# Will this change to a Trainium2 kernel pass its check?

The kernel runs 3 model parts in a row (retnet, t5enc, opt) on the 8 cores of one Trainium2 chip. It is written with Tile and Bass and kept as a source tree under src/, which a build step joins into one file. The check builds it, runs it in the instruction-level simulator with the race detector on, and compares the outputs with a reference. The source before the change passes.

## The change

~~~diff
--- a/src/opt/layer.py
+++ b/src/opt/layer.py
@@ -16,7 +16,6 @@
 from src.opt.qkv import qkv
 from src.opt.start import constants, prompt, vectors
 from src.opt.sums import combine, store
-SLOTS = {"sm": 3, "p": 4, "pt": 2, "yp": 2, "acc": 5, "s": 1, "t": 1, "lane": RINGS["sync"], "slow": SLOW}
 class Opt(Layer):
     def __init__(self, program, out, x, passed):
         super().__init__(program, "opt", out)
@@ -27,7 +26,8 @@
         self.vrows = vector_rows()
         self.weights = Weights(self)
         self.stream.offer("opt", all_loads(self, self.weights))
-        self.plan = Plan(SLOTS)
+        rings = {tag: ring.bufs for tag, ring in (*self.work.items(), *self.psum.items())}
+        self.plan = Plan({**rings, "s": 1, "lane": RINGS["sync"], "slow": SLOW})
         self.network = Network(self.plan)
         self.live = {}
         self.loaded = {}
--- a/src/retnet/config.py
+++ b/src/retnet/config.py
@@ -28,7 +28,7 @@
 """
 ORDER_LAST_MIX = "pv5 ln5 o2 gate5 r2 T5"
 ORDER_FFN = "O3 X2 U0 X3 O4 H0 U1 X4 O5 t1 X5 h1"
-ORDER_DOWN = "U2 U3 H2 U4 H3 U5 H4 D0 H5 R0 D1 R1 L0 D2 R2 D3 R3 D4 R4 D5 R5 L1"
+ORDER_DOWN = "U2 U3 H2 U4 H3 U5 H4 D0 H5 L0 R0 D1 R1 D2 R2 D3 R3 D4 R4 D5 R5"
 def input_shard_spec():
     by_column = dict.fromkeys(("w_q", "w_k", "w_v", "w_g", "w_o", "w_up", "w_down"), (None, EVERY))
     return {**by_column, "g_m": (EVERY,), "log_decay": (EVERY,)}
--- a/src/schedule.py
+++ b/src/schedule.py
@@ -8,7 +8,7 @@
 from src.t5enc.layer import T5Encoder
 BLOCKS = 6
 OPT_BLOCKS = 3
-UNDER_RETNET = ("g_a", "w_k"), ("w_q", "w_v")
+UNDER_RETNET = (("g_a", "w_kqv"),)
 UNDER_T5ENC = ("first_gb", "bias", "vrow", "own_gb"), ("q.0", "k.0", "v.0", "o.0")
 def run_all(tc, ins, outs):
     with ExitStack() as stack:
--- a/src/t5enc/loads.py
+++ b/src/t5enc/loads.py
@@ -5,9 +5,8 @@
 def all_loads(L):
     ins = L.ins
     loads = [Load("g_a", L.g_a, [(L.g_a[:], ins["g_a"][:].rearrange("(p j) -> p j", p=P))])]
-    for name, which in (("w_k", 1), ("w_q", 0), ("w_v", 2)):
-        src = ins[name][:, :].rearrange("(p j) n -> p j n", p=P)
-        loads.append(Load(name, L.main, [(L.w_qkv[which][:, :, :], src)], shared=True))
+    parts = [(L.w_qkv[which], ins[name][:, :].rearrange("(p j) n -> p j n", p=P)) for name, which in (("w_k", 1), ("w_q", 0), ("w_v", 2))]
+    loads.append(Load("w_kqv", L.main, parts))
     for h in range(HEADS):
         loads.append(Load(f"bias{h}", L.bias[h], [(L.bias[h][:], bass.AP(ins["pos_bias"], h * NB, [[1, P], [1, STRIP]]))]))
     loads.append(Load("g_m", L.g_m, [(L.g_m[:], ins["g_m"][:].rearrange("(m p) -> p m", p=P))]))
~~~

## Review

The change touches the Plan rings in src/opt/layer.py, ORDER_DOWN in src/retnet/config.py, UNDER_RETNET in src/schedule.py and the T5 weight loads. Which files make up src, so that the code behind each of these can be found?

~~~text
$ wc -l src/*
     1 src/NAME
   206 src/build.py
    56 src/common/arena.py
    22 src/common/constants.py
    20 src/common/evacuate.py
    44 src/common/exchange.py
    27 src/common/handover.py
    64 src/common/memory.py
     9 src/common/names.py
    31 src/common/norm.py
    17 src/common/order.py
    59 src/common/peers.py
    23 src/common/program.py
    48 src/common/section.py
    17 src/common/softmax.py
    64 src/common/stream.py
    25 src/common/tensor.py
    20 src/common/views.py
     9 src/main.py
    57 src/opt/attention.py
    27 src/opt/config.py
   105 src/opt/layer.py
    74 src/opt/loads.py
    52 src/opt/mlp.py
    44 src/opt/network.py
    37 src/opt/norm.py
    39 src/opt/plan.py
    99 src/opt/planner.py
    32 src/opt/qkv.py
    59 src/opt/ranks.py
    64 src/opt/start.py
    61 src/opt/sums.py
    47 src/retnet/attn.py
    34 src/retnet/config.py
    42 src/retnet/ffn.py
    69 src/retnet/layer.py
    40 src/retnet/loads.py
    61 src/retnet/plan.py
    32 src/retnet/proj.py
   142 src/retnet/startup.py
    33 src/retnet/stats.py
    43 src/schedule.py
    45 src/t5enc/attn.py
    42 src/t5enc/config.py
    87 src/t5enc/ffn.py
   108 src/t5enc/layer.py
    18 src/t5enc/loads.py
    48 src/t5enc/plan.py
    25 src/t5enc/qkv.py
    46 src/t5enc/start.py
    62 src/t5enc/wo.py
  2536 total
~~~

The listing gave the files of src, 2536 lines in total, with src/schedule.py at 43 lines. How does src/schedule.py use UNDER_RETNET and UNDER_T5ENC, and in which order do the three layers run?

~~~text
$ cat -n src/schedule.py | sed -n '1,43p'
1	from contextlib import ExitStack
2	from src.common.handover import Rows
3	from src.common.names import D, OWN
4	from src.common.program import Program
5	from src.opt.layer import Opt
6	from src.opt.start import standard_rows
7	from src.retnet.layer import Retnet
8	from src.t5enc.layer import T5Encoder
9	BLOCKS = 6
10	OPT_BLOCKS = 3
11	UNDER_RETNET = ("g_a", "w_k"), ("w_q", "w_v")
12	UNDER_T5ENC = ("first_gb", "bias", "vrow", "own_gb"), ("q.0", "k.0", "v.0", "o.0")
13	def run_all(tc, ins, outs):
14	    with ExitStack() as stack:
15	        program = Program(tc, ins, stack.enter_context)
16	        arena, stream = program.arena, program.stream
17	        rows_a = [t[:] for t in arena.strip("retnet+t5enc.rows").tiles("rows", BLOCKS, [D])]
18	        own_a = arena.whole("retnet+t5enc.own", [BLOCKS, OWN])
19	        passed = [arena.whole(f"t5enc+opt.pass_{half}", [BLOCKS // 2 * D]) for half in "ab"]
20	        rows_b = [tile[:, i * D:(i + 1) * D] for tile in passed for i in range(BLOCKS // 2)]
21	        to_t5enc = Rows(program, outs[0], rows_a, wide=BLOCKS)
22	        to_opt = Rows(program, outs[1], rows_b, wide=OPT_BLOCKS)
23	        retnet = Retnet(program, outs[0], to_t5enc, own_a)
24	        t5enc = T5Encoder(program, outs[1], rows_a, own_a, to_opt, passed)
25	        opt = Opt(program, outs[2], rows_b[:OPT_BLOCKS], passed[0])
26	        def ahead(layer, groups, under):
27	            return {"L": lambda n: [stream.start_all(f"{layer}.{name}", under.made) for name in groups[n]]}
28	        with tc.manual_schedule():
29	            retnet.start()
30	            program.rank(tc.nc.vector)
31	            retnet.attention()
32	            retnet.feed_forward(ahead("t5enc", UNDER_RETNET, retnet))
33	            program.rank(tc.nc.scalar)
34	            stream.start_all("t5enc.bias")
35	            t5enc.start()
36	            retnet.all_sent()
37	            for i in range(BLOCKS):
38	                to_t5enc.store(i)
39	            stream.start_all("t5enc.")
40	            t5enc.run({**ahead("opt", UNDER_T5ENC, t5enc), "Z": lambda c: standard_rows(opt, c)})
41	            opt.run()
42	        stream.check()
43	        program.exchange.check()
~~~

The listing gave src/common/stream.py at 64 lines, the likely home of the loads stream. How does it offer, place and issue a Load, and what do shared and the names of the loads decide?

~~~text
$ cat -n src/common/stream.py | sed -n '1,64p'
1	from src.common.order import wait_for
2	RINGS = {"sync": 8, "scalar": 3, "gpsimd": 2}
3	SLOW = 3
4	class Load:
5	    def __init__(self, name, tile, parts, queue="sync", shared=False):
6	        self.name, self.tile, self.parts, self.queue, self.shared = name, tile, parts, queue, shared
7	        self.count = 16 * len(parts)
8	    def issue(self, nc):
9	        return [getattr(nc, self.queue).dma_start(out=out, in_=in_() if callable(in_) else in_) for out, in_ in self.parts]
10	class Stream:
11	    def __init__(self, tc):
12	        self.tc, self.nc = tc, tc.nc
13	        self.sems = {q: [tc.alloc_semaphore(f"{q}_load{i}") for i in range(n)] for q, n in RINGS.items()}
14	        self.turn = dict.fromkeys(RINGS, 0)
15	        self.offered = {}
16	        self.slow = []
17	    def offer(self, layer, loads):
18	        for one in loads:
19	            self.offered[f"{layer}.{one.name}"] = one
20	    def next_sem(self, queue):
21	        self.turn[queue] += 1
22	        return self.sems[queue][(self.turn[queue] - 1) % RINGS[queue]]
23	    def start(self, name, after=(), slow=False):
24	        one = self.offered.pop(name)
25	        if one.shared:
26	            [started] = one.issue(self.nc)
27	        else:
28	            sem = self.next_sem(one.queue)
29	            with self.tc.tile_critical(name=name, done={(sem, one.count): [one.tile[:]]}) as section:
30	                for dma in one.issue(self.nc):
31	                    dma.then_inc(sem, 16)
32	            started = Started(section)
33	        if slow:
34	            after = [*after, *self.slow[-SLOW:][:len(self.slow) >= SLOW]]
35	            self.slow.append(started)
36	        wait_for(self.tc, started, after, "leave the DMA engines to others")
37	        return started
38	    def start_all(self, prefix, after=()):
39	        return [self.start(name, after) for name in [*self.offered] if name.startswith(prefix)]
40	    def check(self):
41	        assert not self.offered, f"never loaded: {[*self.offered]}"
42	class Started:
43	    def __init__(self, section):
44	        self.ins = section
45	class Section:
46	    def __init__(self, stream, done):
47	        self.stream, self.done = stream, done
48	        self.count = {}
49	        self.landed = {}
50	    def start(self, name):
51	        one = self.stream.offered.pop(name)
52	        sem = self.stream.next_sem(one.queue)
53	        before = self.count.get(sem, 0)
54	        if before:
55	            getattr(self.stream.nc, one.queue).wait_ge(sem, before)
56	        for dma in one.issue(self.stream.nc):
57	            dma.then_inc(sem, 16)
58	        self.count[sem] = before + one.count
59	        self.landed[name.split(".", 1)[1]] = sem, self.count[sem]
60	    def wait(self, engine, name):
61	        engine.wait_ge(*self.landed[name])
62	    def finish(self):
63	        for sem, count in self.count.items():
64	            self.done.setdefault((sem, count), [])
~~~

src/common/stream.py shows next_sem rotating eight sync semaphores. The listing gave src/t5enc/layer.py at 108 lines. How is main used there?

~~~text
$ cat -n src/t5enc/layer.py | sed -n '1,80p'
1	from src.common.exchange import Block, in_use
2	from src.common.order import run as run_order
3	from src.common.program import Layer
4	from src.common.section import Counter
5	from src.t5enc.attn import attend, normalize, scores, softmax, transpose_mix, transpose_p
6	from src.t5enc.config import ATTENTION, FEED_FORWARD, HAND_OVER, NF, NT, SSQ_GROUPS, START, XT_O
7	from src.t5enc.ffn import down, ffn_unit, ffn_up, send_hid, send_out, store_out
8	from src.t5enc.loads import all_loads
9	from src.t5enc.plan import place
10	from src.t5enc.qkv import project_qk, project_v
11	from src.t5enc.start import constants, late_constants, row_broadcast, row_stats, transpose_x
12	from src.t5enc.wo import (
13	    ffn_columns, ffn_row, ffn_row_on_pool, ffn_stats, mix_view, project_o, residual_t, send_xy, xy_view,
14	)
15	class T5Encoder(Layer):
16	    block: Block
17	    def __init__(self, program, out, x, own, rows, passed):
18	        super().__init__(program, "t5enc", out)
19	        self.x, self.xs, self.rows = x, own, rows
20	        self.pass_a, self.pass_b = passed
21	        place(self)
22	        self.stream.offer("t5enc", all_loads(self))
23	        self.counters = [Counter(self.tc, f"ffn_{n}") for n in ("pe", "dve", "act", "mul")]
24	    def start(self):
25	        constants(self)
26	        self.bank = self.banks["start"]
27	        evacs = []
28	        run_order(START, {
29	            "T": lambda i: transpose_x(self, i),
30	            "U": lambda i: row_stats(self, i),
31	            "R": lambda i: row_broadcast(self, self.split[:, 2 * i:2 * i + 2], self.rb[:, i * 128:(i + 1) * 128]),
32	            "K": lambda i: evacs.append(project_qk(self, 1, i)),
33	            "E": lambda i: evacs.pop(0)(),
34	            "Q": lambda i: project_qk(self, 0, i)(),
35	            "V": lambda b: project_v(self, b)(),
36	        })
37	        late_constants(self)
38	    def run(self, more):
39	        shared = [self.main[:, 0:XT_O // 2], *(landing[:] for landing in (*self.xy, *self.ssq))]
40	        shared += [in_use(t) for t in (self.pass_a, self.pass_b)]
41	        with self.exchange.block(4 * NT + len(SSQ_GROUPS), shared) as self.block:
42	            self.bank = self.banks["attention"]
43	            run_order(ATTENTION, self.attention_steps())
44	            steps = {**self.attention_steps(), **self.feed_forward_steps(), **more}
45	            self.bank = self.banks["hand_over"]
46	            run_order(HAND_OVER, steps)
47	            self.bank = self.banks["ffn"]
48	            run_order(FEED_FORWARD, steps)
49	    def attention_steps(self):
50	        def unit(u):
51	            scores(self, u)
52	            softmax(self, u)
53	        def transposes(u):
54	            transpose_p(self, u, 0)
55	            transpose_p(self, u, 1)
56	        def mix(i):
57	            transpose_mix(self, i)
58	            self.block.gather(("mix", i), mix_view(self, i), self.mixt[i % 2][:])
59	            if i != 1:
60	                arrive_mix(i)
61	        def arrive_mix(i, hold=False):
62	            self.block.arrive(("mix", i), [mix_view(self, i)], hold)
63	        return {
64	            "S": unit,
65	            "P": transposes,
66	            "A": lambda u: attend(self, u),
67	            "N": lambda i: normalize(self, i),
68	            "M": mix,
69	            "H": lambda i: arrive_mix(i, hold=True),
70	            "Y": lambda i: residual_t(self, i),
71	            "V": lambda b: project_v(self, b)(),
72	            "Q": lambda i: project_qk(self, 0, i)(),
73	            "O": lambda i: project_o(self, i),
74	            "X": lambda i: send_xy(self, i),
75	        }
76	    def feed_forward_steps(self):
77	        later = [lambda: None]
78	        def up(i, j):
79	            if j == 0:
80	                ffn_columns(self, 0)
~~~

The listing gave src/opt/layer.py at 105 lines. In what order are work and psum set there relative to the Plan?

~~~text
$ cat -n src/opt/layer.py | sed -n '1,80p'
1	from collections import defaultdict
2	from src.common.exchange import in_use
3	from src.common.handover import Rows
4	from src.common.names import BF16, F32
5	from src.common.program import Layer
6	from src.common.stream import RINGS, SLOW
7	from src.common.tensor import turn
8	from src.common.views import rows
9	from src.opt.attention import attention
10	from src.opt.config import CHUNKS, HT, KT, LAYERS, LOCAL, OWN_NORMS, P, PIECES, WINDOWS, own_base
11	from src.opt.loads import Weights, all_loads, vector_rows
12	from src.opt.mlp import down, out_proj, up
13	from src.opt.network import Network
14	from src.opt.plan import hid_view, place
15	from src.opt.planner import Plan
16	from src.opt.qkv import qkv
17	from src.opt.start import constants, prompt, vectors
18	from src.opt.sums import combine, store
19	SLOTS = {"sm": 3, "p": 4, "pt": 2, "yp": 2, "acc": 5, "s": 1, "t": 1, "lane": RINGS["sync"], "slow": SLOW}
20	class Opt(Layer):
21	    def __init__(self, program, out, x, passed):
22	        super().__init__(program, "opt", out)
23	        self.x, self.passed, self.hid = x, passed, [hid_view(t) for t in x]
24	        self.columns = {}
25	        place(self)
26	        self.rows = Rows(program, out, [rows(t[:]) for t in self.h], by_parity=True)
27	        self.vrows = vector_rows()
28	        self.weights = Weights(self)
29	        self.stream.offer("opt", all_loads(self, self.weights))
30	        self.plan = Plan(SLOTS)
31	        self.network = Network(self.plan)
32	        self.live = {}
33	        self.loaded = {}
34	        self.users = defaultdict(list)
35	    def own_column(self, engine):
36	        if engine not in self.columns:
37	            self.columns[engine] = engine.snap(own_base(self.rank(engine)))
38	        return self.columns[engine]
39	    def ps(self, pool, dims, dt=F32):
40	        return self.psum[pool](dims, dt)
41	    def turn_into(self, key, pool, srcs):
42	        self.live[key] = ps = self.ps(pool, [len(srcs), P], BF16)
43	        return turn(self.nc, rows(ps[:]), srcs, self.consts.ident)
44	    def vec(self, name, layer, k):
45	        group, at, rows = self.vrows[name]
46	        at += layer * rows + k
47	        return self.vcol[group][:, at:at + 1]
48	    def h_tile(self, layer, c, k):
49	        if layer == 0:
50	            return self.x[c][:, k * P:(k + 1) * P]
51	        return self.h[c][:, k // HT, k % HT // 2, k % 2, :]
52	    def norm_vec(self, kind, layer, which, i):
53	        return self.own_gb32[:, 2 * OWN_NORMS.index((kind, layer)) + which, i:i + 1]
54	    def ready(self, key, layer):
55	        return self.loaded.get((key, layer), [])
56	    def halves(self, name, dur, h_ready, loads, mm, split):
57	        if not split:
58	            op = self.plan.add(name, "PE", dur, [*h_ready, *loads], lambda: mm(range(KT)), acquire=("acc",))
59	            return op, op
60	        first = self.plan.add(f"{name}.0", "PE", dur / 2, [h_ready[0], *loads], lambda: mm(range(HT)), acquire=("acc",))
61	        return first, self.plan.add(f"{name}.1", "PE", dur / 2, [first, h_ready[1]], lambda: mm(range(HT, KT)))
62	    def bulk_load(self, name, time, after, lane):
63	        emit = lambda held=(): self.stream.start("opt." + name, held, slow=lane == "slow")
64	        issue = self.plan.add("W" + name, "SP", 0.47, after, emit, acquire=(lane,))
65	        return self.plan.add("M" + name, "DMA", time, [issue], lat=2.0, release=[(issue, lane)])
66	    def load(self, key, layer, after=(), window=None):
67	        loads = self.weights.loads(key, layer)
68	        ops = self.loaded[key, layer] = []
69	        for n, one in enumerate(loads):
70	            time = PIECES[key][layer] * 0.9
71	            hold = [self.plan.milestone(window[0] + (window[1] - window[0]) * n / len(loads))] if window else []
72	            ops.append(self.bulk_load(one.name, time, [*after, *hold], "slow" if window else "lane"))
73	    def make_plan(self):
74	        users = self.users
75	        constants(self)
76	        vectors(self)
77	        h_ready, prev = prompt(self)
78	        for layer in range(LAYERS):
79	            if layer:
80	                start, end = WINDOWS["qkvo", 1]
~~~

The listing gave src/opt/plan.py at 39 lines. Which slot tags do work and psum give the Plan?

~~~text
$ cat -n src/opt/plan.py | sed -n '1,39p'
1	from src.common.arena import Strip
2	from src.common.names import BF16, CORES, D, F32
3	from src.opt.config import CHUNKS, HT, KT, LAYERS, OWN, P, PAIRS, T, VECTORS
4	def place(L):
5	    a = L.arena
6	    L.first_xn = a.strip("opt.first_a").tiles("first_xn", 2, [D]) + a.strip("opt.first_b").tiles("first_xn_b", 1, [D])
7	    L.psum = {tag: a.bank_ring("opt." + tag) for tag in ("acc", "s", "t")}
8	    low(L, a.strip("opt.low"))
9	    mid(L, a.strip("opt.mid"))
10	    vectors(L, a.strip("opt.vectors"))
11	    first(L, a.strip("opt.first_stats"))
12	    L.high = a.strip("opt.high")
13	    L.stats = L.high.tiles("stats", CHUNKS, [CORES, 32], F32)
14	    L.stat, L.stat_t = L.high.tiles("stat", CHUNKS, [32], F32), L.high.tiles("stat_t", CHUNKS, [32], F32)
15	def low(L, strip: Strip):
16	    L.h = strip.tiles("h", CHUNKS, [2, PAIRS, 2, P])
17	    L.m = strip.tiles("m", CHUNKS, [3, 2, P])
18	    L.mix = strip.tiles("mix", CHUNKS, [2, 2, P])
19	    L.res = [strip.tiles(f"res{k}_", CHUNKS, [OWN], F32) for k in range(2)]
20	    sizes = (("sm", [T], F32, 3), ("p", [T], None, 4), ("pt", [2, CHUNKS, P], None, 2), ("yp", [PAIRS, 2, P], None, 2))
21	    L.work = {tag: strip.ring(tag, dims, dt or BF16, bufs=n) for tag, dims, dt, n in sizes}
22	def mid(L, strip: Strip):
23	    L.q_t, L.k_t = strip.tiles("q_t", CHUNKS, [2, P]), strip.tiles("k_t", LAYERS, [2, T])
24	    L.v = strip.tiles("v", LAYERS, [CHUNKS, OWN])
25	    L.xn, L.h_src = strip.tiles("xn", CHUNKS, [OWN]), strip.tiles("h_src", CHUNKS, [2, P])
26	    L.mask = strip.tile("mask", [T], F32)
27	def vectors(L, strip: Strip):
28	    rows = [sum(n for group, _, n in VECTORS if group == g) * LAYERS for g in range(2)]
29	    L.bias = strip.tile("bias", [4, OWN])
30	    L.vrow = [strip.tile(f"vrow{i}", [P], parts=n) for i, n in enumerate(rows)]
31	    L.vcol = [strip.tile(f"vcol{i}", [n], F32) for i, n in enumerate(rows)]
32	    L.first_gb, L.first_gb32 = strip.tile("first_gb", [2, KT]), strip.tile("first_gb32", [2, KT], F32)
33	    L.own_gb, L.own_gb32 = strip.tile("own_gb", [6, 2]), strip.tile("own_gb32", [6, 2], F32)
34	def first(L, strip: Strip):
35	    L.first_stats = [[strip.tile(f"{n}{c}", dims, F32) for n, dims in (("bn", [4, 6]), ("mv", [2]), ("rstd", [1]))]
36	                     for c in range(CHUNKS)]
37	    L.eps = strip.tile("eps", [1], F32)
38	def hid_view(x):
39	    return x.rearrange("p (s m f) -> p s m f", s=2, m=HT)
~~~

Plan's rings now come from work (sm 3, p 4, pt 2, yp 2) and psum (acc, s, t via bank_ring). src/opt/plan.py line 7 makes psum with a.bank_ring, so the counts for acc, s and t come from the arena. How does bank_ring in src/common/arena.py set bufs, and how do strips place tiles?

~~~text
$ cat -n src/common/arena.py | sed -n '1,56p'
1	from math import prod
2	from concourse import mybir
3	from src.common.memory import ALIGN, BANK_MAP, BANKS, MAP
4	from src.common.names import BF16, F32, P
5	BANK_BYTES = 2048
6	def room(dims, dtype):
7	    return -(-prod(dims) * mybir.dt.size(dtype) // ALIGN) * ALIGN
8	class Ring:
9	    def __init__(self, pool, tag, at, bufs, dims=None, dtype=BF16):
10	        self.pool, self.tag, self.at, self.bufs, self.dims, self.dtype = pool, tag, at, bufs, dims, dtype
11	    def __call__(self, dims=None, dtype=None):
12	        dims = self.dims if dims is None else dims
13	        return self.pool.tile([P, *dims], dtype or self.dtype, name=self.tag, tag=self.tag, bufs=self.bufs, offset=self.at)
14	class Turns:
15	    def __init__(self, tiles):
16	        self.tiles, self.n = tiles, -1
17	    def __call__(self):
18	        self.n += 1
19	        return self.tiles[self.n % len(self.tiles)]
20	class Strip:
21	    def __init__(self, pool, region):
22	        self.pool, self.region = pool, region
23	        self.at, size = MAP[region][:2]
24	        self.end = self.at + size
25	    def skip(self, size):
26	        at, self.at = self.at, self.at + size
27	        assert self.at <= self.end, f"{self.region} is {self.at - self.end} bytes short"
28	        return at
29	    def tile(self, name, dims, dtype=BF16, parts=P):
30	        at = self.skip(room(dims, dtype))
31	        name = f"{self.region.split('.')[0].replace('+', '_')}_{name}"
32	        return self.pool.tile([parts, *dims], dtype, name=name, tag=name, bufs=1, offset=at)
33	    def tiles(self, name, n, dims, dtype=BF16):
34	        return [self.tile(f"{name}{i}", dims, dtype) for i in range(n)]
35	    def ring(self, name, dims, dtype=BF16, bufs=1):
36	        at = self.skip(bufs * room(dims, dtype))
37	        return Ring(self.pool, f"{self.region.split('.')[0]}_{name}", at, bufs, dims, dtype)
38	class Arena:
39	    def __init__(self, tc, enter):
40	        self.sbuf = enter(tc.sbuf_pool(name="arena", bufs=1))
41	        self.psum = enter(tc.psum_pool(name="banks", bufs=1))
42	    def strip(self, region):
43	        return Strip(self.sbuf, region)
44	    def whole(self, region, dims, dtype=BF16):
45	        return self.strip(region).tile(region.split(".")[1], dims, dtype)
46	    def banks(self, region, wide=1):
47	        first, n = BANK_MAP[region][:2]
48	        name = region.replace(".", "_")
49	        return [
50	            self.psum.tile([P, 512 * wide], F32, name=f"{name}{k}", tag=f"{name}{k}", bufs=1, offset=(first + k) * BANK_BYTES)
51	            for k in range(0, n, wide)
52	        ]
53	    def bank_ring(self, region):
54	        first, n = BANK_MAP[region][:2]
55	        assert first + n <= BANKS
56	        return Ring(self.psum, region.replace(".", "_"), first * BANK_BYTES, n, dtype=F32)
~~~

The arena places by names, so the offsets and banks are likely in src/common/memory.py. Which byte ranges do the t5enc, retnet and opt strips take, and how many banks does each opt ring hold?

~~~text
$ cat -n src/common/memory.py | sed -n '1,64p'
1	SBUF = 212832
2	ALIGN = 32
3	MAP = {
4	    "consts.all": (212448, 384),
5	    "retnet.start_low": (0, 4096),
6	    "retnet.start_high": (24576, 24576),
7	    "retnet.landing": (0, 49152, "start_low start_high"),
8	    "retnet.w_o": (49152, 16384),
9	    "retnet.w_up": (65536, 16384),
10	    "retnet.attn": (81920, 20480),
11	    "retnet.proj": (102400, 56320),
12	    "retnet.tail": (81920, 24704, "attn proj"),
13	    "retnet.hidden": (109568, 49152, "proj"),
14	    "retnet.x_t": (158720, 24672),
15	    "retnet.w_down": (158720, 12288, "x_t"),
16	    "retnet.late_x1": (177152, 4096, "x_t"),
17	    "retnet.keep": (183392, 14368),
18	    "retnet.x_own": (197760, 3072),
19	    "retnet.early": (200832, 11328),
20	    "retnet+t5enc.rows": (0, 24576, "landing start_low"),
21	    "retnet+t5enc.own": (197760, 3072, "x_own"),
22	    "t5enc.xy": (0, 24576, "rows"),
23	    "t5enc.main": (24576, 49152),
24	    "t5enc.w_gate": (98304, 20480),
25	    "t5enc.w_up": (118784, 20480),
26	    "t5enc.w_down": (139264, 20480),
27	    "t5enc.w_o": (159744, 8192),
28	    "t5enc.small": (167936, 28672),
29	    "t5enc.bias": (200832, 11264),
30	    "t5enc.ffn": (200832, 11264, "bias"),
31	    "t5enc+opt.pass_a": (73728, 12288),
32	    "t5enc+opt.pass_b": (86016, 12288),
33	    "opt.region1": (0, 32768),
34	    "opt.low": (32768, 40960),
35	    "opt.mid": (86016, 12288, "pass_b"),
36	    "opt.region0": (98304, 32768),
37	    "opt.first_a": (131072, 8192),
38	    "opt.first_b": (159744, 4096),
39	    "opt.region2": (131072, 32768, "first_a first_b"),
40	    "opt.region3": (163840, 32768),
41	    "opt.first_stats": (196608, 1152),
42	    "opt.vectors": (197760, 3072),
43	    "opt.high": (200832, 11328),
44	}
45	BANKS = 8
46	BANK_MAP = {
47	    "retnet.all": (0, 8),
48	    "t5enc.low": (0, 4),
49	    "t5enc.start": (4, 4),
50	    "t5enc.scores": (4, 4, "start"),
51	    "t5enc.ffn": (4, 4, "start scores"),
52	    "opt.acc": (0, 5),
53	    "opt.s": (5, 2),
54	    "opt.t": (7, 1),
55	}
56	def check(plan, size, align):
57	    rows = [(*name.split("."), *row[:2], row[2].split() if len(row) > 2 else []) for name, row in plan.items()]
58	    for k, (layers, name, first, n, behind) in enumerate(rows):
59	        assert first % align == 0 and first + n <= size, f"{layers}.{name} does not fit"
60	        for others, other, start, m, _ in rows[:k]:
61	            together = set(layers.split("+")) & set(others.split("+"))
62	            assert not together or first >= start + m or start >= first + n or other in behind, f"{layers}.{name} lies on {other}"
63	check(MAP, SBUF, ALIGN)
64	check(BANK_MAP, BANKS, 1)
~~~

Bank map lines 52 to 54 and ring bufs show acc 5, t 1, s overridden to 1: equal to SLOTS. src/schedule.py line 27 passes under.made as the order of the L step. What do the steps of src/retnet/ffn.py do on R and D, and when is made set?

~~~text
$ cat -n src/retnet/ffn.py | sed -n '1,42p'
1	from src.common.evacuate import plus, times_column, times_gains
2	from src.common.exchange import slots
3	from src.common.names import ACT, BF16, CORES, F32, P
4	from src.common.norm import square
5	from src.common.tensor import blocks, every, product, turn
6	from src.common.views import rows
7	from src.retnet.attn import turn_rows
8	from src.retnet.config import CW, DV, EARLY, H, NE, NJ
9	def out_proj(L, b):
10	    L.o_ps[b] = L.bank([CW])
11	    product(L.nc, L.o_ps[b][:], [(L.mr[b][:, h, j, :], L.wo[:, h, j, :]) for h in range(H) for j in range(NE)])
12	def residual(L, b):
13	    nc, x1b, x1s = L.nc, L.x1b_ring(), L.x1s_ring()
14	    L.x1b[b], L.x1s[b] = x1b, x1s
15	    for out in (x1b, L.x1[b]):
16	        plus(nc, out[:], L.o_ps[b][:], L.xs[:, b, :])
17	    square(nc, L.x1_junk()[:], L.x1[b][:], x1s[:, L.SUM:].bitcast(F32))
18	def send_x1(L, b):
19	    ps = L.bank([NJ, P], BF16)
20	    turn(L.nc, rows(ps[:]), every(L.x1b[b], NJ), L.consts.ident)
21	    times_gains(L.nc, blocks(L.x1s[b][:, 0:L.SUM].bitcast(BF16), NJ), rows(ps[:]), L.gmT)
22	    block = L.mix_block if b in EARLY else L.ffn_block
23	    block.share(("x1", b), L.x1r[b][:], L.x1s[b][:])
24	def up_proj(L, b):
25	    L.u_ps[b] = L.bank([DV])
26	    x1 = lambda c, j: L.x1r[b][:, c, j * P:(j + 1) * P].bitcast(BF16)
27	    product(L.nc, L.u_ps[b][:], [(x1(c, j), L.wup[:, c, j, :]) for c in range(CORES) for j in range(NJ)])
28	def gelu(L, b):
29	    L.hid[b] = L.hid_ring()
30	    times_column(L.nc, L.hid[b][:], L.u_ps[b][:], L.rs2[b][:], ACT.Gelu_apprx_tanh)
31	def turn_hid(L, b):
32	    turn_rows(L, L.hid[b], L.hidT[b])
33	def share_hid(L, b):
34	    L.hid_seen = L.ffn_block.share(("hid", b), slots(L.hr[b][:]), rows(L.hidT[b][:]), sent="sent")
35	def down_proj(L, b):
36	    ps = L.bank([CW])
37	    pairs = [(L.hr[b][:, c, j, :], L.wdn[c // 2][:, c % 2, j, :]) for c in range(CORES) for j in range(NE)]
38	    L.made = [product(L.nc, ps[:], pairs)]
39	    plus(L.nc, L.y[:, b, :], ps[:], L.x1[b][:])
40	def send_rows(L, b):
41	    L.rows.send(L.rows_block, ("rows", b), b, L.y[:, b, :], sent="sent")
42	    L.rows.arrive(L.rows_block, ("rows", b), b)
~~~

Section entry is open: src/common/stream.py line 29 opens a tile_critical, and the docs may state its rule on entry waits and done. Which docs pages speak of tile_critical, critical sections or manual dependencies?

~~~text
$ grep -rnE 'tile_critical|done=|manual_dep|critical section' docs
(library or docs, not printed)
~~~

The grep in docs pointed to docs/trainium-docs/programming-models/02-tile.md lines 118 to 178 for critical sections with done. Old code gave w_k, w_q, w_v no stream semaphore. What must sections that share a semaphore obey there?

~~~text
$ cat -n docs/trainium-docs/programming-models/02-tile.md | sed -n '114,182p'
(library or docs, not printed)
~~~

02-tile.md says that with done= Tile orders a body instruction after earlier accesses to its tensors, that code which depends on what the body did with a listed tile is held until that tile's value is reached, and that the body's own increments of a listed semaphore are held until the count of the section before is complete. src/t5enc/layer.py line 39 shares part of main, up to XT_O, with peers. In src/t5enc/config.py, what are XT_O and START?

~~~text
$ cat -n src/t5enc/config.py | sed -n '1,42p'
1	from src.common.names import CORES, D, EVERY, OWN, P
2	T, FF = 768, 5120
3	NT = T // P
4	HEADS, DH = 4, 64
5	DC = OWN
6	FC = FF // CORES
7	KT_D = D // P
8	NF = FC // P
9	RMS_EPS = 1e-6
10	NB = 2 * T - 1
11	STRIP = T + (NT - 1) * P
12	N_SN, N_PB, N_PT = 2, 4, 8
13	N_XY = 3
14	N_WIDE = 3
15	SSQ_GROUPS = ((0,), (1,), (2, 3), (4, 5))
16	N_HID = 4
17	WK_O, XT_O, WQ_O, WV_O = 0, 8192, 32768, 40960
18	MIX_O = 0
19	HID_O = (24576, 34816, 0, 10240)
20	XYRAW_O = 45056
21	MAIN = 49152
22	SN_O = 0
23	PB_O = SN_O + N_SN * T * 4
24	PT_O = 0
25	JUNK_O = 0
26	START = """
27	    T0 U0 T1 U1 K0 T2 R0 K1 E0 R1 U2 E1 T3 K2 R2 E2 U3 T4 K3 R3 U4 E3 T5 K4 R4 K5 E4 U5
28	    R5 E5 Q0 V0
29	"""
30	ATTENTION = """
31	    S0 Q2 S1 Q1 P0 V5 S2 V1 P1 V4 S3 V3 P2 S4 V2 P3 S5 A0 Q3 A1 N0 P4 M0 A2 P5 S6 Q4 S7 A3 N1
32	    Q5 P6 M1 S8 A4 Y0 P7 A5 S9 N2 O0 P8 A6 X0 S10 H1 A7 M2 N3 P9 S11 O1
33	"""
34	HAND_OVER = """
35	    A8 M3 A9 N4 P10 Y3 P11 X1 M4 A10 A11 F0.0 N5 O2 O3 M5
36	"""
37	FEED_FORWARD = """
38	    F0.1 X2 F0.2 F0.3 X3 O4 O5 X4 F0.4 X5 L0 G1 G2 D0 G3 D1 W0 G4 W1 G5 D2 L1 W2 Z0 D3 Z1 D4 W3 Z2 D5 W4 W5
39	"""
40	def input_shard_spec():
41	    by_column = dict.fromkeys(("w_q", "w_k", "w_v", "w_o", "w_gate", "w_up", "w_down"), (None, EVERY))
42	    return {**by_column, "pos_bias": (EVERY, None), "g_m": (EVERY,)}
~~~

WK_O, XT_O, WQ_O and WV_O are 0, 8192, 32768 and 40960 on src/t5enc/config.py line 17. The D0 product helper and the peers file were not read. What does the check report for the changed kernel?

## Verdict

1. The change merges w_k, w_q and w_v into one three-part section on one sync semaphore, started at L0 before R0, and builds opt's slots from rings.
2. Slots: src/opt/plan.py line 20 gives sm 3, p 4, pt 2, yp 2; BANK_MAP gives acc 5, t 1; s is set to 1. They equal SLOTS.
3. Bytes: main is 24576 to 73728, over landing, w_o and w_up. out_proj reads mr and wo, up_proj reads wup; O5 and U5 precede D0. L0 follows D0, so made is D0's product, and the section waits for it. R0 to R5 together send into the rows, 0 to 24576.
4. Count: the three parts add 48, which Load.count lists for main. Before, Tile's own DMA semaphores ordered the readers; now K, Q and V wait for the listed value.
5. Rotation: w_kqv takes one of eight sync semaphores, so later loads shift by one. Its increments are held until the count of the section before on that semaphore is complete, and that load is already issued. Sync waits at L0 for D0, which precedes it; no cycle was found.
6. Weightiest risk: the t5enc block shares main's first 8192 bytes with peers. K is their reader, and main is listed at 48, so the ready signal likely waits. The collective's own code was not read; this stays open, weighed as small.

Forecast: passes.

## The check

~~~text
tile_stack_retnet_t5enc_opt.py: 49 modules, 2379 lines
Relative error of output 0 in the simulator: 4.518e-03
Relative error of output 1 in the simulator: 6.407e-03
Relative error of output 2 in the simulator: 8.039e-03
1 passed
~~~

## What the pass rests on

The check answered the question of the outcome: 1 passed, with relative errors 4.518e-03, 6.407e-03 and 8.039e-03. The guard weighed for removal is the value 48 at which main is listed. Where in lib does the race detector define SemaphoreRace and RaceCondition?

~~~text
$ grep -rnE 'SemaphoreRace|RaceCondition' lib/concourse
(library or docs, not printed)
~~~

Which lines of the Tile stub describe the done argument of tile_critical, its listed values and what refuses a body?

~~~text
$ grep -rnE 'done=|listed value|largest|adds exactly' lib/concourse/tile_rust.pyi
(library or docs, not printed)
~~~

How do the docs say the simulator treats a wait for less than the sum of several DMAs on one semaphore, and which race does it name?

~~~text
$ grep -rnE '[Rr]ace detector|semaphore race|several DMAs|same semaphore|SemaphoreRace' docs
(library or docs, not printed)
~~~

The lib grep pointed to lib/concourse/race_detector.pyi lines 41 to 53, where SemaphoreRace is a kind of RaceCondition, and to line 141. What do lines 100 to 175 say of a partial wait?

~~~text
$ cat -n lib/concourse/race_detector.pyi | sed -n '100,175p'
(library or docs, not printed)
~~~

The value at which main is listed is lowered to 16 for w_kqv, with the full count kept on the semaphore. Does the detector report K's read of w_k?

The three parts of w_kqv each add 16 to one sync semaphore, and Load.count lists main at their sum, 48. That value makes K, Q and V wait for all three pieces. With main listed at 16 while 48 stays listed without a tile, Tile should still accept the body and the increments of the next section on that semaphore still wait for 48, but PE may read weights after any 16 of the 48 increments, which may come from several DMAs. The kernel should fail with a race between the w_kqv DMAs and the matmuls of src/t5enc/qkv.py.

~~~diff
--- a/src/common/stream.py
+++ b/src/common/stream.py
@@ -26,7 +26,7 @@
             [started] = one.issue(self.nc)
         else:
             sem = self.next_sem(one.queue)
-            with self.tc.tile_critical(name=name, done={(sem, one.count): [one.tile[:]]}) as section:
+            with self.tc.tile_critical(name=name, done={(sem, one.count): [], (sem, 16 if name == "t5enc.w_kqv" else one.count): [one.tile[:]]}) as section:
                 for dma in one.issue(self.nc):
                     dma.then_inc(sem, 16)
             started = Started(section)
~~~

The build should be accepted. The run should stop with the race detector's RaceCondition, possibly its SemaphoreRace kind, where a PE matmul of K0 reads w_k in main against a w_kqv DMA on the sync queue, likely with no deadlock.

~~~text
tile_stack_retnet_t5enc_opt.py: 49 modules, 2379 lines
E   concourse.bass_interp.WorkerRaceCondition: Worker process crashed during simulation: 1 (exit code 1), 2 (exit code 1), 3 (exit code 1), 4 (exit code 1), 5 (exit code 1), 6 (exit code 1), 7 (exit code 1), 8 (exit code 1)
E   Worker 1 raised bass_rust.SemaphoreRace: Activation (I-34958) waits for semaphore $103 sync_load2 >= 80, which can be met by SP (I-2192) (incremented it to 80) and also by SP (I-2194) (incremented it to 112): on hardware the wait may pass after either.
E   (The other workers' errors are in this exception's `raised`, and on stderr.)
1 failed
~~~

## Why

src/t5enc/loads.py gives w_kqv three DMAs into main, so Load.count is 48; the changed kernel lists main at 48 and passed. The try differs only in listing main at 16, with 48 kept without a tile, and raised SemaphoreRace: Activation's wait for sync_load2 >= 80 could be met by one SP instruction that raised it to 80 and another that raised it to 112. These are 64 plus 16 and 64 plus 48, which fits w_kqv; the message names neither load nor tile. The runs do not isolate L0's place after D0, opt's slots or the semaphore rotation. The try's forecast named a PE matmul; the message names Activation's wait. In the versions that passed, Stream.start listed each unshared load's tile at the sum of its DMAs' increments; main listed at 16 of 48 failed.

Read before the verdict: src/schedule.py:1-43, src/common/stream.py:1-64, src/t5enc/layer.py:1-80, src/opt/layer.py:1-80, src/opt/plan.py:1-39, src/common/arena.py:1-56, src/common/memory.py:1-64, src/retnet/ffn.py:1-42, docs/trainium-docs/programming-models/02-tile.md:114-182, src/t5enc/config.py:1-42.
